# Will this change to a Trainium2 kernel pass its check?

The kernel runs 3 model parts in a row (unet, rnnt, qwen05) on the 8 cores of one Trainium2 chip. It is written with Tile and Bass and kept as a source tree under src/, which a build step joins into one file. The check builds it, runs it in the instruction-level simulator with the race detector on, and compares the outputs with a reference. The source before the change passes.

## The change

~~~diff
--- a/src/common/groupnorm.py
+++ b/src/common/groupnorm.py
@@ -5,30 +5,27 @@
 def stats(k, s, parts, t, first=0):
     for i, part in enumerate(parts):
         s.dve.up(k.nc.vector.bn_stats(out=t.stats[:, first + i, :], in_=part))
-def run(k, s, parts, h, outs, t, gain, bias, func, bank, pending=None):
-    nc, v, w, dve = k.nc, k.nc.vector, t.w, s.dve
+def center(k, ps, x, start, stop):
+    return k.nc.tensor.matmul(ps[0:80, 0:1], lhsT=k.c.centers[:], rhs=x, start=start, stop=stop)
+def run(k, s, parts, h, outs, t, gain, bias, func, banks, pending=False):
+    nc, v, w, dve, (ps, ps2) = k.nc, k.nc.vector, t.w, s.dve, (k.arena.banks(n) for n in banks)
     def then(inst):
         dve.wait(dve, dve.up(inst))
-    mean, var, shifted, scale, shift, dev, spread, root = (w[:, i : i + 1] for i in range(8))
-    ps = k.arena.banks(bank)
+    mean, var, shifted, scale, shift, square, spread, root, steep = (w[:, i : i + 1] for i in range(9))
+    dev, spreads = ps[0:80, 0:1], ps2[0:80, 0:1]
     dve.own()
-    then(v.bn_aggr(out=w[:, 0:2], in_=t.stats[:, 0 : len(parts), :]))
-    if pending is not None:
-        then(v.tensor_add(mean, mean, pending))
-    s.pe.wait(dve, dve.n)
-    dve.wait(s.pe, s.pe.up(nc.tensor.matmul(ps[0:80, 0:1], lhsT=k.c.centers[:], rhs=mean, start=True, stop=True)))
-    then(v.tensor_copy(dev, ps[0:80, 0:1]))
-    s.pe.wait(dve, dve.up(v.scalar_tensor_tensor(out=var, in0=dev, scalar=dev, in1=var, op0=ALU.mult, op1=ALU.add)))
-    done = s.pe.up(nc.tensor.matmul(ps[0:80, 1:2], lhsT=k.c.groups[:], rhs=var, start=True, stop=True))
+    s.pe.wait(dve, dve.up(v.bn_aggr(out=w[:, 0:2], in_=t.stats[:, 0 : len(parts), :])))
+    dve.wait(s.pe, s.pe.up(center(k, ps, mean, start=not pending, stop=True)))
+    nc.tensor.matmul(spreads, lhsT=k.c.groups[:], rhs=var, start=True, stop=False)
+    s.pe.wait(dve, dve.up(v.tensor_scalar(out=square, in0=dev, scalar1=dev, scalar2=None, op0=ALU.mult)))
+    done = s.pe.up(nc.tensor.matmul(spreads, lhsT=k.c.groups[:], rhs=square, start=False, stop=True))
     then(v.tensor_sub(shifted, mean, dev))
-    if pending is not None:
-        then(v.tensor_sub(shifted, shifted, pending))
     dve.wait(s.pe, done)
-    s.pool.wait(dve, dve.up(v.tensor_scalar(out=spread, in0=ps[0:80, 1:2], scalar1=EPS, scalar2=None, op0=ALU.add)))
+    s.pool.wait(dve, dve.up(v.tensor_scalar(out=spread, in0=spreads, scalar1=EPS, scalar2=None, op0=ALU.add)))
+    then(v.tensor_mul(steep, shifted, gain))
     dve.wait(s.pool, roots.inverse(k, s, root, spread))
-    then(v.tensor_mul(scale, root, gain))
-    n = dve.up(v.scalar_tensor_tensor(out=shift, in0=shifted, scalar=scale, in1=bias, op0=ALU.mult, op1=ALU.subtract, reverse1=True))
-    s.act.wait(dve, n)
+    dve.up(v.scalar_tensor_tensor(out=shift, in0=steep, scalar=root, in1=bias, op0=ALU.mult, op1=ALU.subtract, reverse1=True))
+    s.act.wait(dve, dve.up(v.tensor_mul(scale, root, gain)))
     if func == mybir.ActivationFunctionType.Identity:
         dve.own()
         last = dve.up(v.tensor_scalar(out=outs.pop(), in0=parts[-1], scalar1=scale, scalar2=shift, op0=ALU.mult, op1=ALU.add))
--- a/src/rnnt/first.py
+++ b/src/rnnt/first.py
@@ -3,7 +3,7 @@
 from src.common import turn
 from src.rnnt import config as cf
 from src.rnnt import lstm
-BANK = 6
+BANK = 0
 def prepare(k, p):
     v, psum, banks = k.nc.vector, k.arena.over(BANK), k.arena.banks
     with order.section(k, pe=[p.rows, *p.hc, k.c.ident, *psum], dve=[p.cols, p.seed, p.state0, p.cell, *psum]) as s:
--- a/src/unet/conv.py
+++ b/src/unet/conv.py
@@ -1,14 +1,17 @@
 from src.unet import config as cf
 def uses(w, h, pair):
     return dict(pe=[w, *h, pair])
-def emit(k, s, w, h, pair):
+def emit(k, s, w, h, pair, x=None):
+    if x is not None:
+        for b in range(2):
+            k.nc.tensor.matmul(pair[0:80, b, 0 : cf.HALF], lhsT=k.c.ident[0:80, 0:80], rhs=x[:, b * cf.HALF : (b + 1) * cf.HALF], start=True, stop=False)
     parts = [(t, j, b) for t in range(cf.KT - 1) for j in (1, 0, 2) for b in range(2)] + [(cf.KT - 1, j, b) for b in range(2) for j in (1, 0, 2)]
     done = []
     for n, (t, j, b) in enumerate(parts):
         lo, hi = b * cf.HALF, b * cf.HALF + cf.HALF
         lo, hi = (max(lo, 1), hi) if j == 0 else (lo, min(hi, cf.T - 1)) if j == 2 else (lo, hi)
         out = pair[0:80, b, lo - b * cf.HALF : hi - b * cf.HALF]
-        mm = k.nc.tensor.matmul(out, lhsT=w[:, j, t, :], rhs=h[t][:, lo + j - 1 : hi + j - 1], start=n < 2, stop=(t, j) == (cf.KT - 1, 2))
+        mm = k.nc.tensor.matmul(out, lhsT=w[:, j, t, :], rhs=h[t][:, lo + j - 1 : hi + j - 1], start=n < 2 and x is None, stop=(t, j) == (cf.KT - 1, 2))
         if n == 0:
             k.stream.open(mm)
         if (t, j) == (cf.KT - 1, 2):
--- a/src/unet/norms.py
+++ b/src/unet/norms.py
@@ -6,8 +6,8 @@
 from src.common import turn
 from src.unet import config as cf
 from src.unet import conv
-ALU, ACTF = mybir.AluOpType, mybir.ActivationFunctionType
-BANK = 2
+ACTF = mybir.ActivationFunctionType
+BANKS = (2, 3)
 def halves(t):
     return [t[:, 0 : cf.HALF], t[:, cf.HALF : cf.T]]
 def banks(pair):
@@ -19,40 +19,40 @@
     if cf.FILL[n]:
         fill.run(k, k.arena.pairs[2], p.zeros, cf.FILL[n])
 def open_section(k, p, source, turned=()):
-    small = [*p.norm, *k.arena.over(BANK), k.c.groups, k.c.centers]
+    small = [*p.norm, *k.arena.over(*BANKS), k.c.groups, k.c.centers]
     return order.section(k, pe=[*small, *turned], dve=[*small, *source], pool=[p.w, k.c.neg_half], act=[p.w, *source])
-def convolved(k, p, source, w, h, pair):
-    return open_section(k, p, [pair, *source], conv.uses(w, h, pair)["pe"])
+def convolved(k, p, w, h, pair, n, x=None):
+    return open_section(k, p, [pair], [*conv.uses(w, h, pair)["pe"], p.pend[n], *([k.c.ident, x] if x else [])])
+def normed(k, s, p, w, h, pair, n, out, gain, bias, func, x=None):
+    groupnorm.center(k, k.arena.banks(BANKS[0]), p.pend[n][:], start=True, stop=False)
+    for b, done in enumerate(conv.emit(k, s, w, h, pair, x)):
+        s.dve.wait(s.pe, done)
+        groupnorm.stats(k, s, [banks(pair)[b]], p, b)
+    groupnorm.run(k, s, banks(pair), out, halves(out), p, p.col[gain], p.col[bias], func, BANKS, pending=True)
 def first(k, p):
     pair = k.arena.pairs[0]
     ps = turn.view(pair[:, 0, :], 80, cf.T)
-    with open_section(k, p, [pair, p.pend], [*p.rows, k.c.ident]) as s:
+    with open_section(k, p, [pair, *p.pend], [*p.rows, k.c.ident]) as s:
         groupnorm.stats(k, s, halves(ps), p)
-        s.dve.wait(s.dve, columns.to_columns(k, s, p.cols[:], [rows[:] for rows in p.rows], BANK))
-        s.dve.up(k.nc.vector.tensor_add(p.pend[:], p.col["b_c1c"], p.col["time"]))
-        groupnorm.run(k, s, halves(ps), p.h[0], halves(p.h[0]), p, p.col["g_r1"], p.col["b_r1"], ACTF.Silu, BANK)
+        s.dve.wait(s.dve, columns.to_columns(k, s, p.cols[:], [rows[:] for rows in p.rows], BANKS[0]))
+        s.dve.up(k.nc.vector.tensor_add(p.pend[0][:], p.col["b_c1c"], p.col["time"]))
+        s.dve.up(k.nc.vector.tensor_copy(p.pend[1][:], p.col["b_c2c"]))
+        s.dve.up(k.nc.vector.tensor_add(p.pend[2][:], p.col["b_c2c"], p.col["b_o"]))
+        groupnorm.run(k, s, halves(ps), p.h[0], halves(p.h[0]), p, p.col["g_r1"], p.col["b_r1"], ACTF.Silu, BANKS)
     send(k, p, 0)
     with order.section(k, dve=[pair, p.x]) as s:
         s.dve.up(k.nc.vector.tensor_copy(p.x[:], ps))
 def second(k, p, pair):
-    with convolved(k, p, [p.pend], p.w1, p.every[0], pair) as s:
-        for b, done in enumerate(conv.emit(k, s, p.w1, p.every[0], pair)):
-            s.dve.wait(s.pe, done)
-            groupnorm.stats(k, s, [banks(pair)[b]], p, b)
-        groupnorm.run(k, s, banks(pair), p.h[1], halves(p.h[1]), p, p.col["g_r2"], p.col["b_r2"], ACTF.Silu, BANK, pending=p.pend[:])
+    with convolved(k, p, p.w1, p.every[0], pair, 0) as s:
+        normed(k, s, p, p.w1, p.every[0], pair, 0, p.h[1], "g_r2", "b_r2", ACTF.Silu)
     send(k, p, 1)
 def third(k, p, pair, beside):
-    with convolved(k, p, [p.x, p.res], p.w2, p.every[1], pair) as s:
-        for b, done in enumerate(conv.emit(k, s, p.w2, p.every[1], pair)):
-            s.dve.wait(s.pe, done)
-            part = halves(p.x)[b]
-            s.dve.wait(s.dve, s.dve.up(k.nc.vector.scalar_tensor_tensor(
-                out=part, in0=banks(pair)[b], scalar=p.col["b_c2c"], in1=part, op0=ALU.add, op1=ALU.add)))
-            groupnorm.stats(k, s, [part], p, b)
-        groupnorm.run(k, s, halves(p.x), p.h[0], halves(p.h[0]), p, p.col["g_at"], p.col["b_at"], ACTF.Identity, BANK)
-        s.act.up(k.nc.scalar.activation(
-            out=p.res[:].rearrange("c r (n s) -> c n r s", s=16), in_=p.x[:].rearrange("c (n r s) -> c n r s", n=6, s=16),
-            func=ACTF.Identity, bias=p.col["b_o"], scale=1.0))
+    with convolved(k, p, p.w2, p.every[1], pair, 1, p.x) as s:
+        normed(k, s, p, p.w2, p.every[1], pair, 1, p.h[0], "g_at", "b_at", ACTF.Identity, p.x)
     send(k, p, 2, beside)
+    with order.section(k, act=[pair, p.res, p.pend[2]]) as s:
+        for b, part in enumerate(banks(pair)):
+            out = p.res[:].rearrange("c r (n s) -> c n r s", s=16)[:, 3 * b : 3 * b + 3, :, :]
+            s.act.up(k.nc.scalar.activation(out=out, in_=part.rearrange("c (n r s) -> c n r s", n=3, s=16), func=ACTF.Identity, bias=p.pend[2][:], scale=1.0))
     k.x.scatter([(cf.RESID, p.resid_d[:, :], p.res[:])], "R c S t -> S (R c) t")
 
--- a/src/unet/plan.py
+++ b/src/unet/plan.py
@@ -16,9 +16,9 @@
         self.rows = [put(f"u_rows{i}", [n, 80], BF16) for i, n in enumerate(cf.SPLIT)]
         self.qrows = put("u_qrows", [3, 128], BF16)
         self.cols, self.qcols = put("u_cols", [80, 10], F32), put("u_qcols", [128, 3], F32)
-        self.bq8, self.pend = put("u_bq8", [128, 2], F32), put("u_pend", [80, 1], F32)
-        self.stats, self.w = put("u_stats", [80, 2, 6], F32), put("u_w", [80, 8], F32)
-        self.x = put("u_x", [80, 768], F32)
+        self.bq8, self.pend = put("u_bq8", [128, 2], F32), [put(f"u_pend{i}", [80, 1], F32) for i in range(3)]
+        self.stats, self.w = put("u_stats", [80, 2, 6], F32), put("u_w", [80, 16], F32)
+        self.x = put("u_x", [80, 768], BF16)
         self.h = [put("u_h0", [80, 768], BF16), second]
         gathers = (put, k.arena.region("unet gathers"))
         self.every = [[place(f"u_every{n}{t}", [128, 768], BF16) for t in range(5)] for n, place in enumerate(gathers)]
~~~

## Review

The diff moves the group-norm mean correction onto the tensor engine with a pending column, drops a copy, shifts BANK in rnnt/first.py and makes p.x BF16. The moved BANK and the second bank need their neighbours. Which lines of src/ take a bank, a pair or an over region from the arena?

~~~text
$ grep -rnE 'BANK|arena\.|\.banks\(|\.over\(|pairs' src
src/qwen05/down.py:8:        k, h, psum = self.k, self.h, [self.k.arena.pairs[n] for n in PAIRS]
src/qwen05/down.py:15:            ps = k.arena.pairs[PAIRS[i]]
src/qwen05/norm.py:11:        k, h, psum = self.k, self.h, self.k.arena.over(self.bank)
src/qwen05/norm.py:34:            ps = self.k.arena.banks(self.bank)
src/qwen05/norm.py:45:    psum = k.arena.over(2)
src/qwen05/norm.py:46:    pe = [rows, work.scaled, k.c.ident, *psum, *k.arena.over(cf.X)]
src/qwen05/norm.py:60:        s.dve.wait(s.pe, s.pe.up(turn.blocks(k, k.arena.banks(2), [work.scaled[:, t * 128 : t * 128 + 128] for t in range(cf.FIRST // 128)], 64)))
src/qwen05/norm.py:61:        ps = turn.view(k.arena.banks(2), 128, cf.FIRST // 2).rearrange("p (k s) -> p k s", s=64)
src/qwen05/layer.py:12:BANK = 2
src/qwen05/layer.py:18:            fill.run(k, k.arena.pairs[0], w.v, count)
src/qwen05/layer.py:27:            joined(k, Fold(k, p, b), Heads(k, p, a, w, Norm(k, p, b, 2, BANK)))
src/qwen05/layer.py:31:        joined(k, Mixed(k, a, w), Heads(k, p, b, w, Norm(k, p, a, 2 * i + 1, BANK)))
src/qwen05/layer.py:36:        joined(k, Mixed(k, b, w), Up(k, p, a, w, LAST, Norm(k, p, b, 2 * i + 1, BANK)), Down(k, a, w))
src/qwen05/layer.py:40:        joined(k, Fold(k, p, a, last=i == 1), Up(k, p, b, w, LAST, None if i else Norm(k, p, a, 2, BANK)), Table(k, "Exp"), Down(k, b, w))
src/qwen05/tables.py:23:    v, psum = k.nc.vector, k.arena.over(7)
src/qwen05/tables.py:29:    nc, v, psum = k.nc, k.nc.vector, k.arena.over(5, 6)
src/qwen05/tables.py:36:            ps = k.arena.banks(5 + n).bitcast(BF16)
src/qwen05/project.py:17:        pe = [w.q, w.k, w.v, h.ht, h.vt, p.perm, k.c.ident, *h.raw, *k.arena.over(2, 4, 6)]
src/qwen05/project.py:18:        return dict(pe=pe, act=[*h.raw, p.cols, h.vt, h.v, *k.arena.over(2, 6)], dve=[*k.arena.over(4), *rope])
src/qwen05/project.py:21:        nc, v, pairs, at = k.nc, k.nc.vector, k.arena.pairs, slice(h.g * cf.HALF, (h.g + 1) * cf.HALF)
src/qwen05/project.py:22:        qk, swapped, vt = pairs[3], pairs[2], k.arena.banks(2)
src/qwen05/plan.py:5:        put = k.arena.region(f"qwen weights {i}")
src/qwen05/plan.py:15:        [self.bank], at = k.arena.over(cf.X), 2 * cf.ROWS * g
src/qwen05/plan.py:17:        self.both, self.x = k.arena.banks(cf.X)[self.span, 0 : cf.WIDE], [k.arena.banks(cf.X)[x, 0 : cf.WIDE] for x in self.rows]
src/qwen05/plan.py:37:        put = k.arena.region("tables")
src/qwen05/plan.py:44:        put = k.arena.region("angles")
src/qwen05/plan.py:47:        places = [k.arena.region(f"qwen half {g}") for g in range(2)]
src/qwen05/plan.py:52:        others = [k.arena.region(f"qwen {name}") for name in ("first", "shared", "slots")]
src/qwen05/plan.py:53:        out = k.arena.region("rnnt out")
src/qwen05/mixed.py:4:BANK = 1
src/qwen05/mixed.py:9:        k, h, psum = self.k, self.h, self.k.arena.over(BANK)
src/qwen05/mixed.py:12:        k, h, n, turned = self.k, self.h, cf.ROWS, self.k.arena.banks(BANK)
src/qwen05/up.py:13:        pairs = [k.arena.pairs[n] for n in set(PAIRS[self.tiles])]
src/qwen05/up.py:14:        parts = dict(pe=[w.gate, w.up, h.ht, *pairs], act=[*pairs, *p.sg], dve=[*pairs, *p.sg, h.hid])
src/qwen05/up.py:22:            (lo, n), ps, sg = cf.HT[at], k.arena.pairs[PAIRS[at]], p.sg[at % 2]
src/qwen05/heads.py:19:        psum, known = k.arena.over(0, 2, 4, 6), [x for f in p.halves[: h.g + 1] for x in (f.k, f.v)]
src/qwen05/heads.py:34:        scores = [k.arena.pairs[x][:, b : b + 1, :] for x in (0, 3) for b in range(2)]
src/schedule.py:37:        return calls, [r.w_back, r.state0, *k.arena.over(4)]
src/schedule.py:41:            fill.run(k, k.arena.pairs[2], r.w_in, qwen_config.FILL)
src/common/arena.py:4:BANK = 512
(101 lines in all)
~~~

In norms.py the sections opened through open_section list bank 2, while the one that copies ps into p.x does not, and p.res was written from p.x with b_o; the rewrite sends the pair itself to ACT after the gather. The bank list stopped at 40 of 101 lines. How does src/common/arena.py map banks, pairs and regions?

~~~text
$ cat -n src/common/arena.py | sed -n '1,80p'
1	from concourse import mybir
2	F32, BF16 = mybir.dt.float32, mybir.dt.bfloat16
3	BYTES = {F32: 4, BF16: 2}
4	BANK = 512
5	KB = 1024
6	SIZE = 207 * KB + 512
7	REGIONS = {
8	    "consts": (0, 1.75),
9	    "tables": (1.75, 11.25),
10	    "unet out": (11.25, 12.5),
11	    "unet weights": (12.5, 27.5),
12	    "rnnt rows": (12.5, 15.25),
13	    "qwen first": (15.25, 22.5),
14	    "rnnt weights": (27.5, 109),
15	    "unet gathers": (54, 62),
16	    "unet convs": (62, 68.5),
17	    "qwen weights 1": (27.5, 70.5),
18	    "qwen half 0": (70.75, 97.75),
19	    "qwen shared": (97.75, 109),
20	    "qwen half 1": (109, 141.5),
21	    "unet work": (109, 145.5),
22	    "rnnt work": (109, 141.5),
23	    "rnnt vectors": (145.5, 151.5),
24	    "rnnt state": (165.5, 166.25),
25	    "rnnt out": (22.5, 27.5),
26	    "unet slots": (151.75, 161.75),
27	    "qwen weights 0": (162, 205),
28	    "zeros": (162, 164),
29	    "unet more": (164, 165.5),
30	    "angles": (205, 207.5),
31	    "qwen slots": (162, 190),
32	}
33	class Arena:
34	    def __init__(self, tc):
35	        self.nc = tc.nc
36	        self.slab = self.nc.alloc_sbuf_tensor("arena", [128, SIZE], mybir.dt.uint8)
37	        self.base = self.nc.sbuf_base - SIZE
38	        sizes = {0: 2, 2: 1, 3: 1, 4: 2, 6: 2}
39	        self.psum = {n: self.nc.alloc_psum_tensor(f"banks{n}", [128, count, BANK], F32) for n, count in sizes.items()}
40	        self.pairs = {n // 2: self.psum[n] for n in (0, 4, 6)}
41	    def banks(self, n):
42	        return self.psum[n][:, 0, :] if n in self.psum else self.psum[n - 1][:, 1, :]
43	    def over(self, *banks):
44	        return [t for n, t in self.psum.items() if not banks or {n, n + t.shape[1] - 1} & set(banks)]
45	    def region(self, name):
46	        return Region(self, *(int(kb * KB) for kb in REGIONS[name]))
47	class Region:
48	    def __init__(self, arena, at, end):
49	        self.arena, self.at, self.end = arena, at, end
50	    def __call__(self, name, shape, dtype):
51	        size = BYTES[dtype]
52	        for n in shape[1:]:
53	            size *= n
54	        at, self.at = self.at, self.at + -(-size // 32) * 32
55	        assert at % 32 == 0 and self.at <= self.end, (name, self.at / KB, self.end / KB)
56	        return self.arena.nc.alloc_sbuf_tensor_at(name, list(shape), dtype, offset=self.arena.base + at)
~~~

The schedule calls arena.over(4) and fill on pairs[2]; both name the PSUM tensor of banks 4 and 5. In which order does src/schedule.py run the unet, rnnt and qwen parts?

~~~text
$ cat -n src/schedule.py | sed -n '1,80p'
1	from src.common import fill
2	from src.common.kernel import Kernel
3	from src.qwen05 import config as qwen_config
4	from src.qwen05 import layer as qwen_layer
5	from src.qwen05 import load as qwen_load
6	from src.qwen05 import norm as qwen_norm
7	from src.qwen05 import plan as qwen_plan
8	from src.qwen05 import tables as qwen_tables
9	from src.rnnt import layer as rnnt_layer
10	from src.rnnt import load as rnnt_load
11	from src.rnnt import plan as rnnt_plan
12	from src.unet import layer as unet_layer
13	from src.unet import load as unet_load
14	from src.unet import plan as unet_plan
15	def run(tc, ins, outs):
16	    k = Kernel(tc, ins, outs)
17	    u, r, q = unet_plan.Plan(k), rnnt_plan.Plan(k), qwen_plan.Plan(k)
18	    w = [qwen_plan.Weights(k, i) for i in range(2)]
19	    send, beside = k.stream.send, k.stream.beside
20	    def in_unet(stage):
21	        if stage == "conv1":
22	            send(unet_load.second(k, u) + [by_sp] + rnnt_load.w_in(k, r, 1, 2))
23	            beside(values + rnnt_load.first(k, r))
24	            qwen_tables.fixed(k, q)
25	        elif stage == "norm3":
26	            rnnt_layer.prepare(k, r)
27	        elif stage == "conv2":
28	            send(rnnt_load.w_in(k, r, 2, 5))
29	            beside(qwen_load.vectors(k, q))
30	        elif stage == "heads":
31	            send(unet_load.fourth(k, u) + rnnt_load.second(k, r)[:1])
32	        elif stage == "residual":
33	            send(rnnt_load.second(k, r)[1:] + rnnt_load.third(k, r))
34	    def ahead():
35	        calls = rnnt_layer.ahead(k, r)
36	        gates.append(k.stream.opened)
37	        return calls, [r.w_back, r.state0, *k.arena.over(4)]
38	    def in_qwen(i, stage):
39	        if stage == "start":
40	            qwen_tables.angles(k, q)
41	            fill.run(k, k.arena.pairs[2], r.w_in, qwen_config.FILL)
42	        elif i == 0 and stage == "project b":
43	            send(qwen_load.up(k, w[0], 0))
44	        elif i == 0 and stage == "up a":
45	            send(qwen_load.down(k, w[0], 0) + qwen_load.projections(k, w[1], 1))
46	        elif i == 0 and stage == "up b":
47	            send(qwen_load.gate(k, w[1], 1))
48	        elif i == 1 and stage == "project a":
49	            send(qwen_load.mixed(k, w[1], 1, 0) + qwen_load.mixed(k, w[1], 1, 1))
50	        elif i == 1 and stage == "project b":
51	            send(qwen_load.up(k, w[1], 1))
52	            k.rows(1, enumerate(q.out1))
53	        elif i == 1 and stage == "up a":
54	            send(qwen_load.down(k, w[1], 1))
55	    with tc.manual_schedule(), k.x.open(u.shared + q.shared):
56	        send(unet_load.first(k, u) + rnnt_load.w_in(k, r, 0, 1))
57	        beside(unet_load.rows(k, u)[1])
58	        by_sp, alike, values = unet_load.third(k, u)
59	        beside(alike)
60	        k.table("Silu")
61	        gates = []
62	        unet_layer.run(k, u, in_unet, ahead)
63	        send(qwen_load.mixed(k, w[0], 0, 0) + qwen_load.mixed(k, w[0], 0, 1), gates * 2)
64	        k.table("Sigmoid")
65	        gates = rnnt_layer.steps(k, r, u.y, u.yrows, u.yout)
66	        unet_layer.send(k, u)
67	        send(qwen_load.gate(k, w[0], 0, 0, 3) + rnnt_load.fourth(k, r) + qwen_load.projections(k, w[0], 0) + qwen_load.gate(k, w[0], 0, 3), gates)
68	        k.table("Exp")
69	        qwen_tables.vectors(k, q)
70	        rnnt_layer.mlp(k, r, u.yrows)
71	        k.x.arrive(hold=True)
72	        k.store(0, u.slots, range(6))
73	        qwen_norm.first(k, q, r.yrows, r)
74	        qwen_layer.run(k, q, w, in_qwen)
75	        k.behind_sends()
76	        for h in q.halves:
77	            k.rows(2, zip(h.tiles, h.slots), k.nc.scalar if h.g else None)
~~~

The sections in norms.py and rnnt/first.py name their tiles through src/common/order.py. What does a section order, and what does own, wait and finished add?

~~~text
$ cat -n src/common/order.py | sed -n '1,80p'
1	from contextlib import contextmanager
2	class Line:
3	    def __init__(self, tc, engine, name):
4	        self.engine, self.sem, self.n = engine, tc.alloc_semaphore(name), 0
5	    def up(self, inst):
6	        inst.then_inc(self.sem, 1)
7	        self.n += 1
8	        return self.n
9	    def wait(self, other, n):
10	        if n > 0:
11	            self.engine.wait_ge(other.sem, n)
12	    def own(self):
13	        self.wait(self, self.n)
14	class Lines:
15	    def __init__(self, tc):
16	        nc = tc.nc
17	        self.pe, self.act, self.dve = Line(tc, nc.tensor, "pe"), Line(tc, nc.scalar, "act"), Line(tc, nc.vector, "dve")
18	        self.pool = Line(tc, nc.gpsimd, "pool")
19	        self.early = []
20	    def finished(self, line, n, *tensors):
21	        self.early.append((line, n, tensors))
22	def look(k, name):
23	    nc, t = k.nc, k.c.looks[name]
24	    if name == "act":
25	        nc.scalar.copy(t[0:1, 0:1], t[0:1, 4:5])
26	    else:
27	        (nc.vector if name == "dve" else nc.gpsimd).memset(t[0:1, 0:1], 0.0)
28	@contextmanager
29	def section(k, **uses):
30	    done, lines = {}, k.lines
31	    lines.early = []
32	    for name in uses:
33	        getattr(lines, name).n = 0
34	    with k.tc.tile_critical(done=done):
35	        for name in sorted(set(uses) - {"pe"}) if "pe" in uses else ():
36	            uses[name] = [*uses[name], k.c.looks[name]]
37	            look(k, name)
38	        yield lines
39	        for line, n, tensors in [(getattr(lines, e), getattr(lines, e).n, t) for e, t in uses.items()] + lines.early:
40	            done.setdefault((line.sem, n), []).extend(t[:] for t in tensors)
41	def joined(k, *stages):
42	    uses = {}
43	    for stage in stages:
44	        for line, tensors in stage.uses().items():
45	            uses[line] = uses.get(line, []) + tensors
46	    with section(k, **uses) as s:
47	        for stage in stages:
48	            stage.emit(s)
49	    for stage in stages:
50	        stage.send()
51	class Stage:
52	    def __init__(self, k):
53	        self.k = k
54	    def uses(self):
55	        return {}
56	    def send(self):
57	        pass
58	class Table(Stage):
59	    def __init__(self, k, func):
60	        self.k, self.func = k, func
61	    def emit(self, s):
62	        self.k.table(self.func)
~~~

The schedule calls rnnt prepare at stage norm3. What does src/rnnt/first.py do with its banks in prepare and ahead?

~~~text
$ cat -n src/rnnt/first.py | sed -n '1,50p'
1	from src.common import columns
2	from src.common import order
3	from src.common import turn
4	from src.rnnt import config as cf
5	from src.rnnt import lstm
6	BANK = 6
7	def prepare(k, p):
8	    v, psum, banks = k.nc.vector, k.arena.over(BANK), k.arena.banks
9	    with order.section(k, pe=[p.rows, *p.hc, k.c.ident, *psum], dve=[p.cols, p.seed, p.state0, p.cell, *psum]) as s:
10	        for rows, out, bank in ((p.hc[0], p.state0[:], BANK), (p.hc[1], p.cell[:].rearrange("p t s -> p (t s)"), BANK + 1)):
11	            s.dve.wait(s.pe, s.pe.up(turn.blocks(k, banks(bank), [rows[:, m * 128 : m * 128 + 128] for m in range(cf.KT)], cf.SEQ)))
12	            s.dve.up(v.tensor_copy(out, turn.view(banks(bank), 128, cf.KT * cf.SEQ)))
13	        s.pe.wait(s.dve, s.dve.n)
14	        s.dve.wait(s.dve, columns.to_columns(k, s, p.cols[:], [p.rows[:]], BANK))
15	        at, bias = 0, p.col["b_in"].rearrange("p (g t) -> p g t", t=cf.KT)
16	        for tiles in cf.GROUPS:
17	            for lo, hi in ((0, 2), (3, 4), (2, 3)):
18	                n = (hi - lo) * len(tiles)
19	                s.dve.up(v.tensor_copy(p.seed[:, at : at + n].rearrange("p (g t) -> p g t", t=len(tiles)), bias[:, lo:hi, tiles[0] : tiles[-1] + 1]))
20	                at += n
21	def ahead(k, p, count):
22	    with order.section(k, pe=[p.seed, p.state0, p.w_back, k.c.ident, *k.arena.over(*cf.BANKS)]) as s:
23	        k.stream.open(lstm.seed(k, p))
24	        todo = lstm.first_step(k, p)
25	        for mm in todo[:count]:
26	            last = mm()
27	        s.pe.up(last)
28	    return todo[count:]
~~~

The schedule hands its stages to the unet's run. In which order does src/unet/layer.py call the stages?

~~~text
$ cat -n src/unet/layer.py | sed -n '1,40p'
1	from src.unet import enter
2	from src.unet import heads
3	from src.unet import leave
4	from src.unet import norms
5	def run(k, p, during, ahead):
6	    pairs = k.arena.pairs
7	    enter.run(k, p)
8	    norms.first(k, p)
9	    def beside(stage):
10	        k.stream.early = 1
11	        during(stage)
12	        k.stream.early = 0
13	    beside("conv1")
14	    norms.second(k, p, pairs[0])
15	    beside("conv2")
16	    norms.third(k, p, pairs[3], lambda: during("norm3"))
17	    k.table("Exp")
18	    heads.run(k, p)
19	    during("heads")
20	    leave.residual(k, p)
21	    during("residual")
22	    leave.run(k, p, *ahead())
23	def send(k, p):
24	    leave.send(k, p)
~~~

Stage norm3, where the schedule calls rnnt prepare, is inside third's send; prepare takes only bank 0 and 1 now, and pairs[0] was last named for second in layer.py. Hazards to close: bank 0 or 3 shared by live tiles, ps left open over the conv, p.x in BF16 and the shifted work region, ACT reading pairs[3] after the gather, PSUM scalars. order.section hands its work to tile_critical with a done table. Which lines of docs explain tile_critical and its done argument?

~~~text
$ grep -rnE 'tile_critical|done=' docs
(library or docs, not printed)
~~~

p.x is now BF16 and goes through the ident. Which lines of src/ call groupnorm, roots.inverse or fill.run, or use the ident?

~~~text
$ grep -rnE 'groupnorm|roots\.|conv\.(emit|uses)|\bp\.x\b|\.pend|fill\.(run|emit)|u\.x\b|ident' src
src/qwen05/norm.py:12:        return dict(pe=[h.h, k.c.ident, *psum], act=[h.bank, h.sq, h.norm, h.h], dve=[h.bank, h.norm, h.h, self.p.cols, *psum], pool=[h.norm, k.c.neg_half])
src/qwen05/norm.py:24:            self.rooted = roots.inverse(self.k, s, n[h.span, 3:4], n[h.span, 2:3], h.span.start)
src/qwen05/norm.py:46:    pe = [rows, work.scaled, k.c.ident, *psum, *k.arena.over(cf.X)]
src/qwen05/norm.py:54:            mine = k.c.ident[0:64, 32 * h.g : 32 * h.g + 32]
src/qwen05/norm.py:58:        s.dve.wait(s.pool, roots.inverse(k, s, n[:, 3:4], n[:, 2:3]))
src/qwen05/layer.py:18:            fill.run(k, k.arena.pairs[0], w.v, count)
src/qwen05/tables.py:9:    with order.section(k, pool=[p.mask, p.perm, p.fold, k.c.ident, k.c.ident32, p.same]) as s:
src/qwen05/tables.py:12:            s.pool.up(g.tensor_copy(p.perm[:, b * 32 : b * 32 + 32], k.c.ident[:, (b ^ 1) * 32 : (b ^ 1) * 32 + 32]))
src/qwen05/tables.py:14:        s.pool.up(g.tensor_copy(p.same[:], k.c.ident32[:, 0:16]))
src/qwen05/tables.py:17:            s.pool.up(g.tensor_tensor(out=p.same[:], in0=p.same[:], in1=k.c.ident32[:, 16 * r : 16 * r + 16], op=ALU.add))
src/qwen05/tables.py:24:    with order.section(k, pe=[p.rows, k.c.ident, *psum], dve=[p.cols, *psum]) as s:
src/qwen05/tables.py:31:    with order.section(k, pe=[k.c.ident, *p.angles4, *psum], dve=dve) as s:
src/qwen05/tables.py:38:                mm = nc.tensor.transpose(ps[:, i * 128 : i * 128 + 128], wide[:, i, :, :].rearrange("p b c -> p (b c)"), k.c.ident[:])
src/qwen05/project.py:17:        pe = [w.q, w.k, w.v, h.ht, h.vt, p.perm, k.c.ident, *h.raw, *k.arena.over(2, 4, 6)]
src/qwen05/project.py:51:            mm = nc.tensor.transpose(turned[:, r * 128 : r * 128 + 128], h.vt[:, r * 128 : r * 128 + 128], k.c.ident[:])
src/qwen05/mixed.py:10:        return dict(pe=[h.mixes, h.mixt, self.w.o, k.c.ident, *psum, h.bank], dve=[*psum, h.mixt])
src/qwen05/heads.py:20:        parts = dict(pe=[h.q, self.w.v, *known, p.mask, k.c.ident, *p.p, *p.pt, *psum], act=[*psum, h.soft, *p.p, *p.pt], dve=[*psum, h.soft, *p.pt, p.bv])
src/schedule.py:41:            fill.run(k, k.arena.pairs[2], r.w_in, qwen_config.FILL)
src/common/turn.py:6:        last = k.nc.tensor.transpose(ps[0:q, at + i * width : at + i * width + p], src, k.c.ident[0:p, 0:p])
src/common/consts.py:7:        self.ident32 = put("ident32", [128, 128], F32)
src/common/consts.py:8:        self.ident = put("ident", [128, 128], BF16)
src/common/consts.py:16:        g.memset(self.ident32[:], 1.0)
src/common/consts.py:18:        g.affine_select(out=self.ident32[:], in_=self.ident32[:], pattern=[[-1, 128]], compare_op=ALU.is_equal, fill=0.0, base=0, channel_multiplier=1)
src/common/consts.py:19:        g.tensor_copy(self.ident[:], self.ident32[:])
src/common/consts.py:24:        g.tensor_tensor(out=self.centers[:], in0=self.ident32[0:80, 0:80], in1=self.groups[:], op=ALU.subtract)
src/common/fill.py:6:    ident = k.c.ident32 if w.dtype == F32 else k.c.ident
src/common/fill.py:8:        mm = k.nc.tensor.matmul(bank, lhsT=ident[:], rhs=cols[:, 0:512], start=True, stop=True)
src/common/fill.py:11:    with order.section(k, pe=[w, k.c.ident32 if w.dtype == F32 else k.c.ident, pair]) as s:
src/common/groupnorm.py:28:    dve.wait(s.pool, roots.inverse(k, s, root, spread))
src/common/attend.py:28:                mm = nc.tensor.matmul(ps[:, 0, width - 128 : width], lhsT=k.c.ident[:], rhs=mask, start=False, stop=True)
src/common/attend.py:52:                nc.tensor.matmul(scores[n % len(scores)][:, 0, :], lhsT=k.c.ident[:], rhs=fill[0][:, 0:512], start=True, stop=True)
src/rnnt/first.py:9:    with order.section(k, pe=[p.rows, *p.hc, k.c.ident, *psum], dve=[p.cols, p.seed, p.state0, p.cell, *psum]) as s:
src/rnnt/first.py:22:    with order.section(k, pe=[p.seed, p.state0, p.w_back, k.c.ident, *k.arena.over(*cf.BANKS)]) as s:
src/rnnt/lstm.py:24:            mm = k.nc.tensor.matmul(out[:, lo : lo + n, :], lhsT=k.c.ident[:], rhs=rhs, start=True, stop=True, skip_group_check=True)
src/rnnt/layer.py:23:        fill.emit(k, k.arena.banks(6), p.w_in, cf.FILL)
src/rnnt/project.py:13:        mm = add(k, out, k.c.ident[0 : cf.ROWS, 0 : cf.ROWS], p.bias[:, i, COLS[b]])
src/rnnt/project.py:16:    with order.section(k, pe=[x, p.bias, k.c.ident, k.arena.pairs[0]]) as s:
src/rnnt/project.py:18:            add(k, out, k.c.ident[0 : cf.ROWS, 0 : cf.ROWS], x[0 : cf.ROWS, COLS[b]], start=True)
src/rnnt/project.py:38:    s.dve.wait(s.pool, roots.inverse(k, s, p.w[:, 1:2], p.w[:, 0:1]))
src/rnnt/up.py:9:    return dict(pe=[p.hn, p.h, p.w_up, p.bias, k.c.ident, *psum], act=[p.cols, p.hid, *psum], dve=[p.cols, p.h, p.hid, *psum], pool=[])
(63 lines in all)
~~~

Accumulation now stays open in bank 2 while other banks are written. Which lines of docs state how start and stop act on a PSUM bank?

~~~text
$ grep -rnE 'start=|accumulat|PSUM bank|zero region|2 ?KB' docs
(library or docs, not printed)
~~~

The docs grep for tile_critical pointed to programming-models/02-tile.md lines 118 to 160: values count from entry and whole tiles are listed. What do the rules say for a shared semaphore and an engine's entry wait?

~~~text
$ cat -n docs/trainium-docs/programming-models/02-tile.md | sed -n '116,168p'
(library or docs, not printed)
~~~

Tile's page says that later code that needs what the body did with a listed tile waits for its done value, that these values are relative to the section's entry, and that several sections may use one semaphore. The changed square reads its scalar from PSUM. What do docs/trainium-docs say of per-partition scalars in PSUM?

~~~text
$ grep -rnE 'scalar1|[Ss]calar (AP|operand|pointer|source)s?.*(PSUM|SBUF)|scalar.*PSUM' docs/trainium-docs
(library or docs, not printed)
~~~

No line printed shows a PSUM scalar refused. What does the PSUM page (02-psum.md, near line 162) say of groups left open and of reads between their matmuls?

~~~text
$ cat -n docs/trainium-docs/memories/02-psum.md | sed -n '135,180p'
(library or docs, not printed)
~~~

By the PSUM page the simulator's group check allows one open group at a time in a bank and quadrant, skip_group_check=True aside; in the diff the open bank-2 group meets no second start. Does the changed kernel pass the check?

## Verdict

1. The change adds pend, x and square through PE groups, splits dev and spreads over banks 2 and 3, moves prepare to banks 0 and 1, stores x as BF16 and writes res in an ACT section.
2. Open groups: by 02-psum.md line 169 the simulator's group check refuses start=True where a group in the same bank and quadrant has not been closed yet, except on a matmul with skip_group_check=True. Conv writes the pair while bank 2 is open; center(mean) stops that group before dev is read, and square stops bank 3 before spread. The ident matmul covers each half before conv adds.
3. Banks: third uses pairs[3] (layer.py 16), prepare now pairs[0], so the later ACT read of pairs[3] is not overwritten by it. Arena.over(2, 3) lists both banks.
4. Waits: the pair, p.res, pend, x and ident are listed in the sections; by 02-tile.md lines 147 to 157 done values are relative to the section's entry, and with done= Tile orders a body instruction behind work on its tensors from before the section. The var matmul follows the bn_aggr wait; steep has its own wait.
5. Memory: x saves 1536 bytes, more than pend and w add.
6. Values: the normalised output, part times scale plus shift, is algebraically the same. first copies x from ps, a turn.view of the pair that likely holds BF16 data, so x likely loses nothing. Pend[2] joins b_c2c and b_o.
7. The largest risk is a PSUM scalar in tensor_scalar. No printed line refuses it, nor shows it accepted for this instruction; it stays open, likely harmless.

Forecast: passes.

## The check

~~~text
tile_stack_unet_rnnt_qwen05.py: 47 modules, 1619 lines
Relative error of output 0 in the simulator: 2.669e-03
Relative error of output 1 in the simulator: 3.640e-03
Relative error of output 2 in the simulator: 4.242e-03
1 passed
~~~

## What the pass rests on

The run passed with relative errors of at most 4.242e-03, so the PSUM scalar was accepted. The ACT residual read of pairs[3] now follows prepare in the traced order. Does the result become wrong when prepare takes banks 6 and 7 again?

BANK = 0 in src/rnnt/first.py guards the convolution sum in pairs[3]. third calls send with beside, which runs prepare, before its ACT section copies pairs[3] into p.res. With BANK = 6, prepare transposes into banks 6 and 7, the two banks of pairs[3], before that copy. Both go through the same PSUM tensor, which both sections list, so no race or uninitialized read should be reported. The residual should instead take columns that hold transposed rnnt states and vectors, and an output should miss the reference.

~~~diff
--- a/src/rnnt/first.py
+++ b/src/rnnt/first.py
@@ -3,7 +3,7 @@
 from src.common import turn
 from src.rnnt import config as cf
 from src.rnnt import lstm
-BANK = 0
+BANK = 6
 def prepare(k, p):
     v, psum, banks = k.nc.vector, k.arena.over(BANK), k.arena.banks
     with order.section(k, pe=[p.rows, *p.hc, k.c.ident, *psum], dve=[p.cols, p.seed, p.state0, p.cell, *psum]) as s:
~~~

Wrong values: the build and the run should finish without a race message, and the comparison with the reference should fail, likely on output 0, because p.res holds prepare's transposes in the first columns of each half.

~~~text
tile_stack_unet_rnnt_qwen05.py: 47 modules, 1619 lines
Relative error of output 0 in the simulator: 2.839e-01
Relative error of output 1 in the simulator: 3.424e-01
Relative error of output 2 in the simulator: 3.482e-01
E   AssertionError: relative error 2.839481e-01 > 2e-2 in output 0
E   assert 0.2839480595060056 < 0.02
1 failed
~~~

## Why

In third of src/unet/norms.py, send runs prepare through beside, and the ACT section that copies pairs[3] into p.res is traced after it. With BANK = 0 in src/rnnt/first.py prepare writes banks 0 and 1, so the sum in banks 6 and 7 is still whole for that copy; with BANK = 6 part of it is overwritten first. The changed kernel passed; with BANK = 6 as the single edit, output 0 had a relative error of 2.839e-01 against a limit of 2e-2, and the printed failure names no race. The runs do not isolate the groups in banks 2 and 3 or the BF16 p.x.

The kernel held where third's sum was read before prepare wrote its banks, or where prepare wrote other banks; it failed where prepare wrote those banks before the copy.

Read before the verdict: src/common/arena.py:1-80, src/schedule.py:1-80, src/common/order.py:1-80, src/rnnt/first.py:1-50, src/unet/layer.py:1-40, docs/trainium-docs/programming-models/02-tile.md:116-168, docs/trainium-docs/memories/02-psum.md:135-180.
